# Will this change to a Trainium2 kernel pass its check?

The kernel runs 3 model parts in a row (loftr, wavlm, wan) on the 8 cores of one Trainium2 chip. It is written with Tile and Bass and kept as a source tree under src/, which a build step joins into one file. The check builds it, runs it in the instruction-level simulator with the race detector on, and compares the outputs with a reference. The source before the change passes.

## The change

~~~diff
--- a/src/common/vectors.py
+++ b/src/common/vectors.py
@@ -1,14 +1,17 @@
 from src.common.arena import Buf
 from src.common.types import BF16, F32
 from src.loftr.config import COLUMN_VECTORS as LOFTR
+from src.loftr.config import OWN_VECTORS
 from src.wan.config import COLUMN_VECTORS as WAN
 from src.wavlm.config import COLUMN_VECTORS as WAVLM
-BANKS = {"first": LOFTR, "later": WAVLM + WAN}
+BANKS = {"first": LOFTR, "own": OWN_VECTORS, "later": WAVLM + WAN}
 SIZES = {name: sum(e[1] for e in entries) for name, entries in BANKS.items()}
 BUFS = [
     Buf("vec.rows_first", (128,), BF16, "start", "start"),
+    Buf("vec.rows_own", (128,), BF16, "start", "start"),
     Buf("vec.rows_later", (128,), BF16, "start", "loftr.down"),
     Buf("vec.cols_first", (SIZES["first"],), F32, "start", "loftr.up"),
+    Buf("vec.cols_own", (SIZES["own"],), F32, "start", "loftr.up"),
     Buf("vec.cols_later", (SIZES["later"],), F32, "start", "wan.end"),
 ]
 class Vectors:
--- a/src/loftr/attention.py
+++ b/src/loftr/attention.py
@@ -56,60 +56,61 @@
         root = k.sbuf("loftr.root")[:, 0 : (hi - lo) * PART].rearrange("p (t m) -> p t m", m=PART)
         k.nc.scalar.activation(root, total, ACT.Ln, bias=k.consts.value(FLOOR))
         k.nc.scalar.activation(root, root, ACT.Exp, scale=-1.0)
-        out = self.mix[:].rearrange("p s (j t) -> p t (s j)", t=TILES)[:, lo:hi, :]
-        k.nc.vector.tensor_tensor(out, mix, root, ALU.mult)
+        out = self.mix[:].rearrange("p s (t j) -> p t s j", t=TILES)[:, lo:hi, :, :]
+        k.nc.vector.tensor_tensor(out, *(x.rearrange("p t (s j) -> p t s j", s=8) for x in (mix, root)), ALU.mult)
 def heads(k):
     q = Qkv(k)
-    dve, pool = k.nc.vector, k.nc.gpsimd
     q.moments(0)
     q.moments(1)
-    q.roots(0)
+    q.roots(0, 1)
+    k.vectors.turn("first")
+    q.moments(2)
+    q.roots(2)
+    q.scalar_moments(3)
+    q.normalize(0)
+    q.normalize(1)
+    q.turn(0)
+    q.moments(4)
+    q.roots(4)
+    q.columns(0)
+    q.normalize(2)
+    q.normalize(3)
+    q.normalize(4)
+    q.project(0, "k")
+    q.turn(1)
+    q.project(0, "qv")
     biases(k)
-    q.moments(2)
-    q.normalize(0, dve)
-    q.normalize(1, pool)
-    q.turn(0)
-    q.moments(3)
-    q.roots(1)
-    q.columns(0)
-    q.normalize(2, dve)
-    q.normalize(3, pool)
-    q.moments(4)
-    q.roots(2)
-    q.project(0)
-    q.turn(1)
     q.exponents(0, "k")
     q.exponents(0, "q")
-    q.normalize(4, dve)
     q.turn(2)
     q.store(0, "k")
     q.store(0, "q")
-    q.values(0)
     k.live["loftr.heads"] = q
 def attend(k):
     q, a = k.live["loftr.heads"], Attention(k)
     q.columns(1)
+    q.values(0)
     q.columns(2)
     a.key_rows(0)
     a.scores(0)
     q.project(1)
+    q.exponents(1, "k")
+    q.exponents(1, "q")
     a.states(0)
     q.project(2)
-    q.exponents(1, "k")
-    q.exponents(1, "q")
     q.store(1, "k")
     q.store(1, "q")
     q.values(1)
     a.values(0)
     a.key_rows(1)
     a.scores(1)
-    a.divide(0)
     q.exponents(2, "k")
     q.exponents(2, "q")
+    a.states(1)
+    a.divide(0)
     q.store(2, "k")
     q.store(2, "q")
     q.values(2)
-    a.states(1)
     a.values(1)
     a.scores(2)
     a.states(2)
--- a/src/loftr/config.py
+++ b/src/loftr/config.py
@@ -7,9 +7,10 @@
 EPS = 1e-5
 FLOOR = 1e-6
 COLUMN_VECTORS = (
-    ("loftr_g_a", 6, 128, None), ("loftr_b_a", 6, 128, None), ("loftr_b_q", 1, 128, own_heads), ("loftr_b_k", 1, 128, own_heads),
+    ("loftr_g_a", 6, 128, None), ("loftr_b_a", 6, 128, None),
     ("loftr_g_m", 6, 128, None), ("loftr_b_m", 6, 128, None), ("loftr_b_mup", 12, 128, None),
 )
+OWN_VECTORS = (("loftr_b_q", 1, 128, own_heads), ("loftr_b_k", 1, 128, own_heads))
 ROW_BIASES = ("b_o", "b_mdown")
 SHARDS = {}
 
--- a/src/loftr/load.py
+++ b/src/loftr/load.py
@@ -1,7 +1,7 @@
 from src.common.consts import causal_table
 from src.common.own import own_heads, own_tokens
 from src.common.stream import Load
-from src.common.types import PART
+from src.common.types import CHUNK, PART
 from src.loftr.config import ROW_BIASES, TILES
 LOADS = [
     *(Load(f"loftr.w_{name}", own=128) for name in "kqv"), Load("loftr.w_o"), Load("loftr.w_mup:0"), Load("loftr.w_mup:1"),
@@ -14,16 +14,17 @@
 def rows(k, batch):
     k.live["loftr.x"] = x = k.sbuf("loftr.x")
     for i in range(TILES):
-        batch.add(x, x[i::TILES, :], k.ins["loftr_x"][own_tokens(k.pids[batch.queue], i), :])
+        batch.add(x, x[CHUNK * i : CHUNK * i + CHUNK, :], k.ins["loftr_x"][own_tokens(k.pids[batch.queue], i), :])
 def small(k, batch):
     nc, t = k.nc, k.live
     t["loftr.rows"], t["loftr.causal"] = rows, mask = k.sbuf("loftr.rows"), k.sbuf("loftr.causal")
     nc.gpsimd.memset(rows[0:3, :], 0.0)
     for i, name in enumerate(ROW_BIASES):
         batch.add(rows, rows[i : i + 1, :], k.ins["loftr_" + name].rearrange("(o c) -> o c", o=1))
-    own = k.ins["loftr_b_v"].rearrange("(o c) -> o c", o=1)[:, own_heads(k.pids[batch.queue], 128)]
-    batch.add(rows, rows[2:3, 0:128], own)
     batch.add(mask, mask[:], nc.inline_tensor(causal_table(), name="loftr_causal")[:, :])
     t["loftr.v"] = v = k.sbuf("loftr.v")
     nc.gpsimd.memset(v[:], 1.0)
+def own(k, batch):
+    rows = k.live["loftr.rows"]
+    batch.add(rows, rows[2:3, 0:128], k.ins["loftr_b_v"].rearrange("(o c) -> o c", o=1)[:, own_heads(k.pids[batch.queue], 128)])
 
--- a/src/loftr/mlp.py
+++ b/src/loftr/mlp.py
@@ -1,4 +1,4 @@
-from src.common.exchange import ROWS, SLOTS
+from src.common.exchange import SLOTS
 from src.common.linear import accumulate, row_bias
 from src.common.norm import layer_stats, normalize
 from src.common.transpose import columns_with_gain, rows_to_columns
@@ -54,10 +54,10 @@
         for i in range(3):
             at = slice(384 * n + i * 128, 384 * n + (i + 1) * 128)
             nc.tensor.transpose(ps[:, i, :], y[:, at], k.consts.ident[0:TOKENS, 0:TOKENS])
-        of_block, out = (x.rearrange("p k (j t) -> p k j t", j=16) for x in (ps[:], yT[:, 3 * n : 3 * n + 3, :]))
-        nc.vector.tensor_copy(out, of_block[:, :, :, 0:4])
+        of_block = ps[:].rearrange("p k (t j) -> p k j t", j=16)[:, :, :, 0:4]
+        nc.vector.tensor_copy(yT[:, 3 * n : 3 * n + 3, :].rearrange("p k (j t) -> p k j t", j=16), of_block)
     k.exchange.send(0, SLOTS, yT[:].rearrange("p k t -> p (k t)"))
-    k.exchange.send(1, ROWS, y[:], sizes=dict(t=5, j=16))
+    k.exchange.send(1, dict(repeat="R (t j) c -> S (R j) t c"), y[:], sizes=dict(t=5, j=16))
     k.exchange.close()
 def output(k):
     k.nc.sync.dma_start(out=k.outs[0].rearrange("(t p) c -> p t c", p=128), in_=k.live["loftr.y_all"][:])
--- a/src/loftr/plan.py
+++ b/src/loftr/plan.py
@@ -12,6 +12,7 @@
     Buf("loftr.causal", (128,), BF16, "start", "loftr.attn"),
     Buf("loftr.x_all", (D,), BF16, "start", "loftr.attn", bufs=TILES),
     Buf("loftr.x", (D,), BF16, "start", "loftr.out", rows=TOKENS),
+    Buf("loftr.junk", (D,), BF16, "loftr.qkv", "loftr.qkv"),
     Buf("loftr.hT", (6, TILES * PART), BF16, "loftr.qkv", "loftr.attn"),
     Buf("loftr.e", (256,), F32, "loftr.qkv", "loftr.attn", bufs=4),
     Buf("loftr.qT", (TILES * PART,), BF16, "loftr.qkv", "loftr.attn"),
--- a/src/loftr/qkv.py
+++ b/src/loftr/qkv.py
@@ -20,13 +20,23 @@
         for n in range(2):
             nc.vector.bn_stats(raw[:, n, :], self.x[i][:, D // 2 * n : D // 2 * (n + 1)])
         nc.vector.bn_aggr(self.stat[g][0][:, i % 2, :], raw[:])
-    def roots(self, g):
-        n = GROUPS[g][1] - GROUPS[g][0]
-        mv, rstd = self.stat[g]
-        inverse_root(self.k, rstd[:, 0:n], mv[:, 0:n, 1], EPS)
-    def normalize(self, i, engine):
+    def roots(self, *tiles):
+        mv, rstd = self.stat[tiles[0] // 2]
+        at = slice(tiles[0] % 2, tiles[-1] % 2 + 1)
+        inverse_root(self.k, rstd[:, at], mv[:, at, 1], EPS)
+    def scalar_moments(self, i):
+        k, nc, x, junk = self.k, self.k.nc, self.x[i][:], self.k.sbuf("loftr.junk")
         mv, rstd = self.stat[i // 2]
-        normalize(self.k, self.x[i][:], self.x[i][:], mv[:, i % 2, 0:1], rstd[:, i % 2 : i % 2 + 1], engine)
+        mean, root = mv[:, i % 2, 0:1], rstd[:, i % 2 : i % 2 + 1]
+        sums, minus = k.small("loftr_sums", [128, 2]), k.small("loftr_minus", [128, 1])
+        nc.scalar.activation(junk[:], x, ACT.Copy, accum_out=sums[:, 0:1])
+        nc.scalar.activation(minus[:], sums[:, 0:1], ACT.Copy, scale=-1.0 / D)
+        nc.scalar.activation(mean, sums[:, 0:1], ACT.Copy, scale=1.0 / D)
+        nc.scalar.activation(junk[:], x, ACT.Square, bias=minus[:], accum_out=sums[:, 1:2])
+        inverse_root(k, root, sums[:, 1:2], EPS, 1.0 / D)
+    def normalize(self, i):
+        mv, rstd = self.stat[i // 2]
+        normalize(self.k, self.x[i][:], self.x[i][:], mv[:, i % 2, 0:1], rstd[:, i % 2 : i % 2 + 1])
     def turn(self, g):
         k, (lo, hi) = self.k, GROUPS[g]
         self.banks[g] = banks = [k.psum([128, 3, (hi - lo) * PART], BF16) for _ in range(2)]
@@ -44,17 +54,19 @@
                     nc.vector.tensor_scalar(out, bank[:, n, :], gain[:, at], bias[:, at], op0=ALU.mult, op1=ALU.add)
                 else:
                     nc.scalar.activation(out, bank[:, n, :], ACT.Identity, bias=bias[:, at], scale=gain[:, at])
-    def project(self, g):
+    def project(self, g, names="kqv"):
         k, nc, t, (lo, hi) = self.k, self.k.nc, self.k.live, GROUPS[g]
-        if hi - lo == 1:
-            bank = k.psum([128, 3, PART])
-            views = bank[:, 0, :], bank[:, 1, :], bank[:, 2:3, :]
-        else:
-            views = k.psum([128, (hi - lo) * PART])[:], k.psum([128, (hi - lo) * PART])[:], k.psum([128, hi - lo, PART])[:]
-        self.ps |= {(g, name): view for name, view in zip("kqv", views)}
-        for name in "kq":
-            accumulate(nc, self.ps[g, name], [(t["loftr.w_" + name][:, f, :], self.hT[:, f, span(g)]) for f in range(6)])
-        for i in range(lo, hi):
+        if "k" in names:
+            if hi - lo == 1:
+                bank = k.psum([128, 3, PART])
+                views = bank[:, 0, :], bank[:, 1, :], bank[:, 2:3, :]
+            else:
+                views = k.psum([128, (hi - lo) * PART])[:], k.psum([128, (hi - lo) * PART])[:], k.psum([128, hi - lo, PART])[:]
+            self.ps |= {(g, name): view for name, view in zip("kqv", views)}
+        for name in names:
+            if name != "v":
+                accumulate(nc, self.ps[g, name], [(t["loftr.w_" + name][:, f, :], self.hT[:, f, span(g)]) for f in range(6)])
+        for i in range(lo, hi) if "v" in names else ():
             pairs = [(self.hT[:, f, i * PART : (i + 1) * PART], t["loftr.w_v"][:, f, :]) for f in range(6)]
             accumulate(nc, self.ps[g, "v"][:, i - lo, :], [row_bias(k, t["loftr.rows"], 3, 2, 0, 128, PART), *pairs])
     def exponents(self, g, name):
@@ -69,7 +81,7 @@
         out = self.k.live["loftr.v"][:, GROUPS[g][0] : GROUPS[g][1], :, 0:64]
         self.k.nc.scalar.copy(out, self.ps.pop((g, "v")).rearrange("p t (h c) -> p t h c", h=2))
 def biases(k):
-    k.vectors.turn("first")
+    k.vectors.turn("own")
     one = k.small("loftr_b1", [128, 2])
     k.live["loftr.b1"] = [one[:, 0:1], one[:, 1:2]]
     for n, name in enumerate("kq"):
--- a/src/schedule.py
+++ b/src/schedule.py
@@ -15,9 +15,9 @@
 LOGS, EXPS, GELU = "natural_log_exp_and_others", "exp_and_others", "gelu_apprx_tanh_and_others"
 WORK = {
     "start": (
-        loftr_load.tokens, batch("first", "scalar", ident, vectors_of("first"), loftr_load.small),
-        tables(LOGS), load("loftr.w_k", "loftr.w_q", "loftr.w_v"), batch("rows", "sync", loftr_load.rows),
-        load("loftr.w_o", "loftr.w_mup:0", "loftr.w_mup:1"),
+        loftr_load.tokens, tables(LOGS), batch("first", "scalar", ident, vectors_of("first"), loftr_load.small),
+        load("loftr.w_k"), batch("own", "sync", vectors_of("own"), loftr_load.own), load("loftr.w_q", "loftr.w_v", "loftr.w_o"),
+        batch("rows", "sync", loftr_load.rows), load("loftr.w_mup:0", "loftr.w_mup:1"),
         batch("later", "sync", vectors_of("later"), wavlm_load.small, other_tables, wan_load.small, wavlm_load.positions),
         opened("loftr.mix"), fill(4),
     ),
--- a/src/wavlm/out.py
+++ b/src/wavlm/out.py
@@ -8,7 +8,7 @@
     k.live["wavlm.x"] = x = k.sbuf("wavlm.x")
     for h, _ in halves.HALVES:
         for t in range(4):
-            k.nc.sync.dma_start(out=x[64 * h + t : 64 * h + 64 : 4, :], in_=k.live["loftr.y"][t::5, HALF * h : HALF * (h + 1)])
+            k.nc.sync.dma_start(out=x[64 * h + t : 64 * h + 64 : 4, :], in_=k.live["loftr.y"][16 * t : 16 * t + 16, HALF * h : HALF * (h + 1)])
 def out_projection(k):
     nc, t = k.nc, k.live
     t["wavlm.z"], t["wavlm.xn"] = z, xn = k.sbuf("wavlm.z"), k.sbuf("wavlm.xn")
~~~

## Review

The diff adds a third bank, "own", to BANKS and two buffers, vec.rows_own and vec.cols_own, in src/common/vectors.py, but shows no hunk in the class Vectors below them. How does that class load, transpose and slice a bank, and does anything there assume two banks or a fixed row count?

~~~text
$ cat -n src/common/vectors.py | sed -n '1,60p'
1	from src.common.arena import Buf
2	from src.common.types import BF16, F32
3	from src.loftr.config import COLUMN_VECTORS as LOFTR
4	from src.wan.config import COLUMN_VECTORS as WAN
5	from src.wavlm.config import COLUMN_VECTORS as WAVLM
6	BANKS = {"first": LOFTR, "later": WAVLM + WAN}
7	SIZES = {name: sum(e[1] for e in entries) for name, entries in BANKS.items()}
8	BUFS = [
9	    Buf("vec.rows_first", (128,), BF16, "start", "start"),
10	    Buf("vec.rows_later", (128,), BF16, "start", "loftr.down"),
11	    Buf("vec.cols_first", (SIZES["first"],), F32, "start", "loftr.up"),
12	    Buf("vec.cols_later", (SIZES["later"],), F32, "start", "wan.end"),
13	]
14	class Vectors:
15	    def __init__(self, k):
16	        self.k, self.at, self.banks = k, {}, {}
17	    def add(self, bank, batch):
18	        k = self.k
19	        self.banks[bank] = rows, cols = k.sbuf("vec.rows_" + bank), k.sbuf("vec.cols_" + bank)
20	        k.nc.vector.memset(rows[:], 0.0)
21	        at = 0
22	        for name, n, width, own in BANKS[bank]:
23	            src = k.ins[name]
24	            if len(src.shape) == 2:
25	                src = src.rearrange("o c -> (o c)")
26	            src = src.rearrange("(r p) -> r p", p=width)
27	            if own:
28	                src = src[own(k.pids[batch.queue], n), :]
29	            batch.add(rows, rows[at : at + n, 0:width], src)
30	            while name in self.at:
31	                name += "+"
32	            self.at[name] = (cols, at, n)
33	            at += n
34	    def turn(self, bank):
35	        nc, (rows, cols) = self.k.nc, self.banks.pop(bank)
36	        ps = self.k.psum([128, 128], BF16)
37	        nc.tensor.transpose(ps[:], rows[:], self.k.consts.ident)
38	        nc.vector.tensor_copy(cols[:], ps[:, 0 : SIZES[bank]])
39	    def tile(self, name):
40	        return self.at[name][0]
41	    def __getitem__(self, name):
42	        cols, at, n = self.at[name]
43	        return cols[:, at : at + n]
~~~

Vectors.add memsets a rows tile, batches rows into it, and turn at lines 34-38 reads that tile later; no line assumes two banks. The new vec.rows_own ends its life at "start" like vec.rows_first, while its turn moves later in heads. How does the Buf class imported from src/common/arena.py place buffers, and what do the two phase names and bufs mean for sharing bytes?

~~~text
$ cat -n src/common/arena.py | sed -n '1,75p'
1	import re
2	from dataclasses import dataclass
3	from src.common.stages import at
4	from src.common.types import F32, PART
5	SBUF_BYTES = 209_000
6	BANK = 2048
7	@dataclass(frozen=True)
8	class Buf:
9	    name: str
10	    shape: tuple
11	    dtype: object
12	    first: str
13	    last: str
14	    bufs: int = 1
15	    rows: int = PART
16	    @property
17	    def bytes(self):
18	        n = 4 if self.dtype == F32 else 2
19	        for d in self.shape:
20	            n *= d
21	        return -(-n // 32) * 32
22	    def meets(self, other):
23	        return at(self.first) <= at(other.last) and at(other.first) <= at(self.last)
24	def place(bufs):
25	    placed = []
26	    for b in sorted(bufs, key=lambda b: (-b.bytes * b.bufs, b.name)):
27	        size, low = b.bytes * b.bufs, 0
28	        for start, end, _ in sorted((s, e, o.name) for s, e, o in placed if b.meets(o)):
29	            if start - low >= size:
30	                break
31	            low = max(low, end)
32	        placed.append((low, low + size, b))
33	    top = max(e for _, e, _ in placed)
34	    assert top <= SBUF_BYTES, f"the plan needs {top} bytes of a partition"
35	    return {b.name: s for s, _, b in placed}, top
36	class Live(dict):
37	    def __init__(self, bufs):
38	        super().__init__()
39	        self.bufs, self.stage = bufs, "start"
40	    def __getitem__(self, name):
41	        b = self.bufs.get(name)
42	        assert b is None or at(b.first) <= at(self.stage) <= at(b.last), f"{name} in {self.stage}: planned for {b.first} ... {b.last}"
43	        return super().__getitem__(name)
44	class Arena:
45	    def __init__(self, tc, pool, psum, bufs):
46	        self.tc, self.pool, self.banks = tc, pool, psum
47	        self.bufs = {b.name: b for b in bufs}
48	        assert len(self.bufs) == len(bufs), "two buffers of one name"
49	        self.offsets, self.top = place(bufs)
50	        self.live = Live(self.bufs)
51	    def sbuf(self, name, rows=None):
52	        b = self.bufs[name]
53	        assert at(b.first) <= at(self.live.stage) <= at(b.last), f"{name} taken in {self.live.stage}: planned for {b.first} ... {b.last}"
54	        shape = [rows or b.rows, *b.shape]
55	        return self.pool.tile(shape, b.dtype, name=re.sub(r"\W", "_", name), tag=name, bufs=b.bufs, offset=self.offsets[name])
56	    def psum(self, shape, dtype=F32, kind="one"):
57	        return self.banks.tile(shape, dtype, name="ps_" + kind, tag=kind, **KINDS[kind])
58	KINDS = {"one": dict(offset=0, bufs=7), "warm": dict(offset=7 * BANK, bufs=1)}
~~~

arena.py lines 22-35 and 55 showed it: place lets two buffers share bytes when their stages do not meet, and sbuf passes that fixed offset. Hazards named: (a) vec.rows_own, planned "start" but read in turn inside heads, may lie under a loftr.qkv buffer written earlier, such as loftr.junk; (b) row orders; (c) queue order. Which sizes and stages does each Buf have?

~~~text
$ grep -rnE 'Buf\(|^TOKENS|^D =|^TILES|^D,' src
src/wan/config.py:2:D, HALF = 1536, 768
src/wan/config.py:3:TILES = 12
src/wan/config.py:5:TOKENS = 64
src/wan/plan.py:5:    Buf("wan.w_mod/b", (TILES, 768), BF16, "wavlm.mlp", "wan.attn"),
src/wan/plan.py:6:    Buf("wan.w_mod/a", (TILES, 384), BF16, "wavlm.qkv", "wavlm.gather"),
src/wan/plan.py:7:    Buf("wan.w_ck", (TILES, 256), BF16, "wavlm.qkv", "wan.values"),
src/wan/plan.py:8:    Buf("wan.w_cv", (TILES, 256), BF16, "wavlm.gather", "wan.attn"),
src/wan/plan.py:9:    Buf("wan.w_q", (TILES, 256), BF16, "wavlm.attn", "wan.values"),
src/wan/plan.py:10:    Buf("wan.w_k", (TILES, 256), BF16, "wavlm.attn", "wan.values"),
src/wan/plan.py:11:    Buf("wan.w_v", (TILES, 256), BF16, "wavlm.gather", "wan.v"),
src/wan/plan.py:12:    Buf("wan.w_o:0", (6, D), BF16, "wan.mod", "wan.out"),
src/wan/plan.py:13:    Buf("wan.w_o:1", (6, D), BF16, "wan.x", "wan.out"),
src/wan/plan.py:14:    Buf("wan.w_cq:0", (6, D), BF16, "wan.qk", "wan.queries"),
src/wan/plan.py:15:    Buf("wan.w_cq:1", (6, D), BF16, "wan.qk", "wan.queries"),
src/wan/plan.py:16:    Buf("wan.w_co:0", (6, D), BF16, "wan.gates", "wan.crossout"),
src/wan/plan.py:17:    Buf("wan.w_co:1", (6, D), BF16, "wan.gates", "wan.crossout"),
src/wan/plan.py:18:    Buf("wan.w_up", (TILES, HIDDEN), BF16, "wan.gates", "wan.up"),
src/wan/plan.py:19:    Buf("wan.w_down", (HTILES, D), BF16, "wan.gates", "wan.down"),
src/wan/plan.py:22:    Buf("wan.rows", (D,), BF16, "start", "wan.reduce"),
src/wan/plan.py:23:    Buf("wan.cos_in", (4, 64), BF16, "start", "loftr.down"),
src/wan/plan.py:24:    Buf("wan.sin_in", (4, 64), BF16, "start", "loftr.down"),
src/wan/plan.py:25:    Buf("wan.twice", (4, 64, 2), BF16, "start", "loftr.down", bufs=2),
src/wan/plan.py:26:    Buf("wan.cosT", (512,), BF16, "loftr.qkv", "wan.rope"),
src/wan/plan.py:27:    Buf("wan.sinT", (512,), BF16, "loftr.qkv", "wan.rope"),
src/wan/plan.py:28:    Buf("wan.mem", (2, D), BF16, "wavlm.qkv", "wan.values"),
src/wan/plan.py:29:    Buf("wan.memT", (TILES, MEMORY), BF16, "wavlm.attn", "wan.attn"),
src/wan/plan.py:30:    Buf("wan.silu", (TILES,), BF16, "wavlm.attn", "wan.values"),
src/wan/plan.py:31:    Buf("wan.mod_own/b", (6,), F32, "wan.values", "wan.queries"),
src/wan/plan.py:32:    Buf("wan.mod/b", (48,), F32, "wan.x", "wan.reduce"),
src/wan/plan.py:33:    Buf("wan.mod_own/a", (3,), F32, "wavlm.attn", "wan.mod"),
src/wan/plan.py:34:    Buf("wan.mod/a", (24,), F32, "wavlm.attn", "wan.reduce"),
src/wan/plan.py:35:    Buf("wan.gate2", (HALF,), F32, "wan.gates", "wan.out"),
src/wan/plan.py:36:    Buf("wan.gate5", (HALF,), F32, "wan.gates", "wan.reduce"),
src/wan/plan.py:37:    Buf("wan.ck", (2, MEMORY), BF16, "wavlm.gather", "wan.crossout"),
src/wan/plan.py:38:    Buf("wan.cv", (2, 256), BF16, "wan.memory", "wan.crossout"),
src/wan/plan.py:39:    Buf("wan.csq", (2, MEMORY), BF16, "wavlm.gather", "wan.values"),
src/wan/plan.py:40:    Buf("wan.cstat", (MEMORY,), F32, "wavlm.gather", "wan.attn"),
src/wan/plan.py:41:    Buf("wan.cstat_all", (MEMORY,), F32, "wavlm.mlp", "wan.attn"),
src/wan/plan.py:42:    Buf("wan.crk", (MEMORY,), F32, "wan.v", "wan.attn"),
src/wan/plan.py:43:    Buf("wan.ck_all", (8, 2, MEMORY), BF16, "wan.x", "wan.cross"),
(171 lines in all)
~~~

The list was cut at wan.plan; it showed wan.cosT and wan.sinT, 1024 bytes each, beginning in loftr.qkv, so buffers beginning there may share the bytes of vec.rows_own. Which other Buf entries across src touch "start" or "loftr.qkv", with what sizes?

~~~text
$ grep -rnE 'Buf\(.*"(start|loftr\.qkv|loftr\.attn|stage)"|for .* in .*Buf|^(TOKENS|TILES|D|D,.*|HIDDEN|HTILES|PART|CHUNK|GROUPS|STAGES|BUFS).*=' src
src/wan/config.py:2:D, HALF = 1536, 768
src/wan/config.py:3:TILES = 12
src/wan/config.py:5:TOKENS = 64
src/wan/config.py:7:HIDDEN, HTILE, HTILES = 560, 112, 5
src/wan/plan.py:22:    Buf("wan.rows", (D,), BF16, "start", "wan.reduce"),
src/wan/plan.py:23:    Buf("wan.cos_in", (4, 64), BF16, "start", "loftr.down"),
src/wan/plan.py:24:    Buf("wan.sin_in", (4, 64), BF16, "start", "loftr.down"),
src/wan/plan.py:25:    Buf("wan.twice", (4, 64, 2), BF16, "start", "loftr.down", bufs=2),
src/wan/plan.py:26:    Buf("wan.cosT", (512,), BF16, "loftr.qkv", "wan.rope"),
src/wan/plan.py:27:    Buf("wan.sinT", (512,), BF16, "loftr.qkv", "wan.rope"),
src/wan/plan.py:53:    Buf("wan.b_v", (256,), BF16, "start", "wan.values"),
src/wan/plan.py:104:BUFS = [*WEIGHTS, *EARLY, *SELF, *CROSS]
src/wan/mod.py:5:PARTS = {"a": (3, "wan_b_mod"), "b": (6, "wan_b_mod+")}
src/wavlm/config.py:2:D, HALF = 768, 384
src/wavlm/config.py:4:TOKENS = 64
src/wavlm/config.py:5:HIDDEN = 384
src/wavlm/plan.py:4:BUFS = [
src/wavlm/plan.py:5:    Buf("wavlm.w_q", (6, 128), BF16, "start", "wavlm.qkv"),
src/wavlm/plan.py:6:    Buf("wavlm.w_k", (6, 128), BF16, "start", "wavlm.qkv"),
src/wavlm/plan.py:7:    Buf("wavlm.w_v", (6, 128), BF16, "start", "wavlm.qkv"),
src/wavlm/plan.py:8:    Buf("wavlm.w_o", (6, D), BF16, "loftr.qkv", "wavlm.out"),
src/wavlm/plan.py:11:    Buf("wavlm.rows", (D,), BF16, "start", "wavlm.reduce"),
src/wavlm/plan.py:12:    Buf("wavlm.gains", (4, HALF), BF16, "loftr.qkv", "wavlm.end"),
src/wavlm/plan.py:13:    Buf("wavlm.pos", (2, 2, 256), BF16, "start", "wavlm.attn"),
src/wavlm/plan.py:15:    Buf("wavlm.hT", (8, 6 * TOKENS), BF16, "loftr.qkv", "wavlm.qkv"),
src/wavlm/plan.py:18:    Buf("wavlm.kp", (2, 512), BF16, "start", "wavlm.attn"),
src/common/stages.py:1:STAGES = (
src/common/warm.py:3:BUFS = [Buf("warm", (512,), BF16, "start", "wan.end")]
src/common/consts.py:7:BUFS = [
src/common/consts.py:8:    Buf("consts", (sum(COLUMNS.values()),), BF16, "start", "wan.end"),
src/common/consts.py:9:    Buf("ident", (128,), BF16, "start", "wan.end"),
src/common/consts.py:10:    Buf("ones", (128,), BF16, "start", "wan.end"),
src/common/consts.py:11:    Buf("const_values", (8,), F32, "start", "wan.end"),
src/common/consts.py:12:    Buf("ones32", (128,), F32, "start", "wan.attn"),
src/common/consts.py:13:    Buf("pair_mean", (128,), F32, "start", "wan.crossout"),
src/common/vectors.py:8:BUFS = [
src/common/vectors.py:9:    Buf("vec.rows_first", (128,), BF16, "start", "start"),
src/common/vectors.py:10:    Buf("vec.rows_later", (128,), BF16, "start", "loftr.down"),
src/common/vectors.py:11:    Buf("vec.cols_first", (SIZES["first"],), F32, "start", "loftr.up"),
src/common/vectors.py:12:    Buf("vec.cols_later", (SIZES["later"],), F32, "start", "wan.end"),
(70 lines in all)
~~~

Hazard (a) needs the stage in which heads runs and what runs before it. Which stage of src/schedule.py holds heads and attend?

~~~text
$ cat -n src/schedule.py | sed -n '1,65p'
1	from concourse import mybir
2	from src.common import consts, vectors, warm
3	from src.common.kernel import Kernel
4	from src.common.stages import STAGES
5	from src.common.steps import batch, close, fill, ident, load, opened, other_tables, step, tables, turn_vectors, vectors_of
6	from src.loftr import attention, load as loftr_load, mlp, plan as loftr_plan
7	from src.wan import attention as wan_attention, cross, enter, fold, load as wan_load, memory, mlp as wan_mlp, mod
8	from src.wan import out as wan_out, plan as wan_plan, qkv as wan_qkv, rope
9	from src.wavlm import attention as wavlm_attention, load as wavlm_load, mlp as wavlm_mlp, out as wavlm_out
10	from src.wavlm import plan as wavlm_plan, qkv as wavlm_qkv
11	PLAN = [*consts.BUFS, *warm.BUFS, *vectors.BUFS, *loftr_plan.BUFS, *wavlm_plan.BUFS, *wan_plan.BUFS]
12	LOADS = [*loftr_load.LOADS, *wavlm_load.LOADS, *wan_load.LOADS]
13	EXCHANGES = {**loftr_plan.EXCHANGES, **wavlm_plan.EXCHANGES, **wan_plan.EXCHANGES}
14	ORDERED = {getattr(mybir.EngineType, e) for e in ("SP", "PE", "DVE", "Activation")}
15	LOGS, EXPS, GELU = "natural_log_exp_and_others", "exp_and_others", "gelu_apprx_tanh_and_others"
16	WORK = {
17	    "start": (
18	        loftr_load.tokens, batch("first", "scalar", ident, vectors_of("first"), loftr_load.small),
19	        tables(LOGS), load("loftr.w_k", "loftr.w_q", "loftr.w_v"), batch("rows", "sync", loftr_load.rows),
20	        load("loftr.w_o", "loftr.w_mup:0", "loftr.w_mup:1"),
21	        batch("later", "sync", vectors_of("later"), wavlm_load.small, other_tables, wan_load.small, wavlm_load.positions),
22	        opened("loftr.mix"), fill(4),
23	    ),
24	    "loftr.qkv": (attention.heads,),
25	    "loftr.attn": (
26	        attention.attend, load("loftr.w_mdown:0", "loftr.w_mdown:1", "wavlm.w_q", "wavlm.w_k", "wavlm.w_v"),
27	        opened("loftr.y"), fill(2),
28	    ),
29	    "loftr.out": (mlp.out_projection, fill(1)),
30	    "loftr.up": (tables(GELU), mlp.up),
31	    "loftr.down": (mlp.down, tables(LOGS), opened("wavlm.mix"), turn_vectors, rope.tables, fill(1.5)),
32	    "wavlm.qkv": (load("wavlm.w_o", "wavlm.w_up", "wavlm.w_down", "wan.w_mod/a"), wavlm_out.load_residual, batch("gains", "sync", wavlm_load.gains), load("wan.w_ck"), wavlm_qkv.qkv),
33	    "wavlm.attn": (
34	        wavlm_attention.attend,
35	        opened("wavlm.h2"), fill(3),
36	    ),
37	    "wavlm.out": (wavlm_out.out_projection,),
38	    "wavlm.gather": (
39	        wavlm_out.gather_rows, close, batch("memory", "sync", wan_load.memory, gate="wavlm.h2"), load("wan.w_k", "wan.w_q", "wan.w_v"), mlp.output, opened("wavlm.parts"),
40	        wavlm_out.residual_rows, tables(EXPS), mod.silu, step(mod.modulation, "a"), tables(GELU), fill(4),
41	    ),
42	    "wavlm.mlp": (wavlm_mlp.mlp, step(mod.send, "a", 1), close, opened("wan.x"), tables(LOGS)),
43	    "wan.mod": (load("wan.w_mod/b"), memory.columns, memory.keys),
44	    "wan.memory": (),
45	    "wavlm.reduce": (wavlm_mlp.reduce, fill(0.5)),
46	    "wavlm.end": (),
47	    "wan.x": (fold.round_bias, step(mod.gain, 1), enter.enter, load("wan.w_o:0", "wan.w_o:1"), opened("wan.stats")),
48	    "wan.values": (fold.biases, step(fold.weights, "k"), step(fold.weights, "q"), step(mod.modulation, "b")),
49	    "wan.qk": (
50	        wan_qkv.rows_copy, step(fold.weights, "v"), step(wan_qkv.project, "k"), step(rope.send_stats, "stat_k", "cstat"), step(mod.send, "b", 2), close,
51	        opened("wan.stats_q", "b"), step(wan_qkv.project, "q"), step(rope.send_stats, "stat_q"), close, opened("wan.mix"),
52	        load("wan.w_cv", "wan.w_cq:0", "wan.w_cq:1"), enter.residual,
53	    ),
54	    "wan.v": (
55	        step(wan_qkv.values, (0,)), step(rope.turn, "q", 0), step(rope.turn, "q", 1), step(rope.turn, "k", 0), step(rope.turn, "k", 1),
56	        step(wan_qkv.values, (1,)), rope.key_scale, step(rope.scale_key, 0), step(rope.scale_key, 1), step(wan_qkv.values, (2,)),
57	    ),
58	    "wan.rope": (rope.query_scale,),
59	    "wan.attn": (wan_attention.attend, memory.scale_keys, memory.values),
60	    "wan.gates": (memory.send, close, load("wan.w_co:0", "wan.w_co:1", "wan.w_up", "wan.w_down"), opened("wan.h2"), mod.gates, step(mod.gain, 4)),
61	    "wan.out": (wan_out.out_projection, fill(1)),
62	    "wan.queries": (cross.queries, wan_out.out_residual, fill(1)),
63	    "wan.cross": (cross.cross,),
64	    "wan.crossout": (wan_out.cross_out, fill(0.5)),
65	    "wan.gather": (wan_out.gather_rows, enter.send_output, close, opened("wan.parts"), tables(GELU), fill(4)),
~~~

schedule.py line 24 showed heads running in stage loftr.qkv, after "start", so vec.rows_own is read past its planned life; the truncated list left out src/loftr/plan.py, which the diff gives the new loftr.junk. Which loftr buffers begin in loftr.qkv, which end in "start", and with what sizes do they enter the placement of vec.rows_own?

~~~text
$ cat -n src/loftr/plan.py | sed -n '1,60p'
1	from src.common.arena import Buf
2	from src.common.types import BF16, F32, PART
3	from src.loftr.config import D, HIDDEN, TILES, TOKENS
4	BUFS = [
5	    *(Buf(f"loftr.w_{name}", (6, 128), BF16, "start", "loftr.attn") for name in "qkv"),
6	    Buf("loftr.w_o", (6, D), BF16, "start", "loftr.out"),
7	    Buf("loftr.w_mup:0", (3, HIDDEN), BF16, "start", "loftr.up"),
8	    Buf("loftr.w_mup:1", (3, HIDDEN), BF16, "start", "loftr.up"),
9	    Buf("loftr.w_mdown:0", (6, D), BF16, "loftr.attn", "loftr.down"),
10	    Buf("loftr.w_mdown:1", (6, D), BF16, "loftr.attn", "loftr.down"),
11	    Buf("loftr.rows", (D,), BF16, "start", "loftr.down"),
12	    Buf("loftr.causal", (128,), BF16, "start", "loftr.attn"),
13	    Buf("loftr.x_all", (D,), BF16, "start", "loftr.attn", bufs=TILES),
14	    Buf("loftr.x", (D,), BF16, "start", "loftr.out", rows=TOKENS),
15	    Buf("loftr.hT", (6, TILES * PART), BF16, "loftr.qkv", "loftr.attn"),
16	    Buf("loftr.e", (256,), F32, "loftr.qkv", "loftr.attn", bufs=4),
17	    Buf("loftr.qT", (TILES * PART,), BF16, "loftr.qkv", "loftr.attn"),
18	    Buf("loftr.kT", (TILES * PART,), BF16, "loftr.qkv", "loftr.attn"),
19	    Buf("loftr.v", (TILES, 2, 65), BF16, "start", "loftr.attn"),
20	    Buf("loftr.k_rows", (4, 128), BF16, "loftr.qkv", "loftr.attn"),
21	    Buf("loftr.s", (2, TILES, 128), BF16, "loftr.qkv", "loftr.attn"),
22	    Buf("loftr.state", (2, 65), BF16, "loftr.qkv", "loftr.attn", bufs=2),
23	    Buf("loftr.root", (256,), F32, "loftr.qkv", "loftr.attn", bufs=2),
24	    Buf("loftr.mix", (8, TOKENS), BF16, "loftr.attn", "loftr.up"),
25	    Buf("loftr.mix_in", (8, TOKENS), BF16, "start", "loftr.out"),
26	    Buf("loftr.x2", (D,), F32, "loftr.out", "loftr.down", rows=TOKENS),
27	    Buf("loftr.x2n", (D,), BF16, "loftr.out", "loftr.up", rows=TOKENS),
28	    Buf("loftr.h2T", (6, TOKENS), BF16, "loftr.up", "loftr.up"),
29	    Buf("loftr.zh", (6, TOKENS), F32, "loftr.up", "loftr.up", bufs=2),
30	    Buf("loftr.hid", (12, TOKENS), BF16, "loftr.up", "loftr.down"),
31	    Buf("loftr.y", (D,), BF16, "loftr.down", "wavlm.attn", rows=TOKENS),
32	    Buf("loftr.yT", (6, 64), BF16, "loftr.down", "wavlm.attn"),
33	    Buf("loftr.y_all", (TILES, D), BF16, "loftr.qkv", "wavlm.gather"),
34	]
35	EXCHANGES = {"loftr.mix": ("loftr.mix_in",), "loftr.y": ("wavlm.hT", "loftr.y_all")}
~~~

The plan showed loftr.hT, loftr.e, loftr.qT, loftr.kT and loftr.y_all beginning in loftr.qkv, with sizes above 256 bytes, placed before vec.rows_own; overlap is possible. arena.py line 55 passes offset to pool.tile. What does the library do when a tile with an explicit offset overlaps an older tile of another tag still to be read: release, wait, or refuse?

~~~text
$ grep -rnE '(overlap|release).*(tile|tag|slot|offset)|(tile|tag|slot|offset).*(overlap|release)' docs
(library or docs, not printed)
~~~

The search pointed to docs/trainium-docs/programming-models/02-tile.md line 48: tiles with hand offsets may overlap, and Tile adds waits for a first write, the line being cut there. What does the whole paragraph say of reading the older tile after a newer overlapping tile was written: an error, a cycle or a bad read?

~~~text
$ cat -n docs/trainium-docs/programming-models/02-tile.md | sed -n '44,60p'
(library or docs, not printed)
~~~

The docs paragraph showed it: the first write of a newer overlapping tile waits for the older tile's last use; it names no error. The placement now decides: loftr.w_mdown begins in loftr.attn, so bytes free in "start" and loftr.qkv may hold vec.rows_own and loftr.junk together. Which Buf entries begin in a later loftr stage or end in these two, and what is loftr HIDDEN?

~~~text
$ grep -rnE 'Buf\(.*, "loftr\.[a-z]+", "|Buf\(.*"(start|loftr\.qkv)"(, [a-z=0-9A-Z]+)*\)|HIDDEN.*=|^ +"start"|^GROUPS|Buf\(f"|Buf\($' src
src/wan/config.py:7:HIDDEN, HTILE, HTILES = 560, 112, 5
src/wan/plan.py:26:    Buf("wan.cosT", (512,), BF16, "loftr.qkv", "wan.rope"),
src/wan/plan.py:27:    Buf("wan.sinT", (512,), BF16, "loftr.qkv", "wan.rope"),
src/wavlm/config.py:5:HIDDEN = 384
src/wavlm/plan.py:8:    Buf("wavlm.w_o", (6, D), BF16, "loftr.qkv", "wavlm.out"),
src/wavlm/plan.py:12:    Buf("wavlm.gains", (4, HALF), BF16, "loftr.qkv", "wavlm.end"),
src/wavlm/plan.py:15:    Buf("wavlm.hT", (8, 6 * TOKENS), BF16, "loftr.qkv", "wavlm.qkv"),
src/wavlm/plan.py:23:    Buf("wavlm.mix_all", (8, TOKENS), BF16, "loftr.down", "wavlm.out"),
src/schedule.py:17:    "start": (
src/common/stages.py:2:    "start", "loftr.qkv", "loftr.attn", "loftr.out", "loftr.up", "loftr.down",
src/common/vectors.py:9:    Buf("vec.rows_first", (128,), BF16, "start", "start"),
src/loftr/config.py:6:HIDDEN = 1536
src/loftr/plan.py:5:    *(Buf(f"loftr.w_{name}", (6, 128), BF16, "start", "loftr.attn") for name in "qkv"),
src/loftr/plan.py:9:    Buf("loftr.w_mdown:0", (6, D), BF16, "loftr.attn", "loftr.down"),
src/loftr/plan.py:10:    Buf("loftr.w_mdown:1", (6, D), BF16, "loftr.attn", "loftr.down"),
src/loftr/plan.py:15:    Buf("loftr.hT", (6, TILES * PART), BF16, "loftr.qkv", "loftr.attn"),
src/loftr/plan.py:16:    Buf("loftr.e", (256,), F32, "loftr.qkv", "loftr.attn", bufs=4),
src/loftr/plan.py:17:    Buf("loftr.qT", (TILES * PART,), BF16, "loftr.qkv", "loftr.attn"),
src/loftr/plan.py:18:    Buf("loftr.kT", (TILES * PART,), BF16, "loftr.qkv", "loftr.attn"),
src/loftr/plan.py:20:    Buf("loftr.k_rows", (4, 128), BF16, "loftr.qkv", "loftr.attn"),
src/loftr/plan.py:21:    Buf("loftr.s", (2, TILES, 128), BF16, "loftr.qkv", "loftr.attn"),
src/loftr/plan.py:22:    Buf("loftr.state", (2, 65), BF16, "loftr.qkv", "loftr.attn", bufs=2),
src/loftr/plan.py:23:    Buf("loftr.root", (256,), F32, "loftr.qkv", "loftr.attn", bufs=2),
src/loftr/plan.py:24:    Buf("loftr.mix", (8, TOKENS), BF16, "loftr.attn", "loftr.up"),
src/loftr/plan.py:26:    Buf("loftr.x2", (D,), F32, "loftr.out", "loftr.down", rows=TOKENS),
src/loftr/plan.py:27:    Buf("loftr.x2n", (D,), BF16, "loftr.out", "loftr.up", rows=TOKENS),
src/loftr/plan.py:28:    Buf("loftr.h2T", (6, TOKENS), BF16, "loftr.up", "loftr.up"),
src/loftr/plan.py:29:    Buf("loftr.zh", (6, TOKENS), F32, "loftr.up", "loftr.up", bufs=2),
src/loftr/plan.py:30:    Buf("loftr.hid", (12, TOKENS), BF16, "loftr.up", "loftr.down"),
src/loftr/plan.py:31:    Buf("loftr.y", (D,), BF16, "loftr.down", "wavlm.attn", rows=TOKENS),
src/loftr/plan.py:32:    Buf("loftr.yT", (6, 64), BF16, "loftr.down", "wavlm.attn"),
src/loftr/plan.py:33:    Buf("loftr.y_all", (TILES, D), BF16, "loftr.qkv", "wavlm.gather"),
src/loftr/qkv.py:5:GROUPS = ((0, 2), (2, 4), (4, 5))
~~~

The list showed HIDDEN 1536, no buffer but vec.rows_first living only in "start" and none living only in loftr.qkv, so loftr.junk and vec.rows_own may both fall on the bytes of loftr.w_mdown. In src/loftr/qkv.py, what do turn, columns, normalize and biases read, and on which engines?

~~~text
$ cat -n src/loftr/qkv.py | sed -n '1,80p'
1	from src.common.linear import accumulate, row_bias
2	from src.common.norm import inverse_root, normalize
3	from src.common.types import ACT, ALU, BF16, PART
4	from src.loftr.config import D, EPS
5	GROUPS = ((0, 2), (2, 4), (4, 5))
6	def span(g):
7	    lo, hi = GROUPS[g]
8	    return slice(lo * PART, hi * PART)
9	class Qkv:
10	    def __init__(self, k):
11	        t = k.live
12	        self.k, self.x, self.hT = k, t["loftr.x_all"], k.sbuf("loftr.hT")
13	        t["loftr.qT"], t["loftr.kT"] = k.sbuf("loftr.qT"), k.sbuf("loftr.kT")
14	        self.stat, self.banks, self.ps, self.e = {}, {}, {}, {}
15	    def moments(self, i):
16	        k, nc, g = self.k, self.k.nc, i // 2
17	        if i % 2 == 0:
18	            self.stat[g] = k.small("loftr_mv", [128, 2, nc.vector.BN_AGGR_DIM]), k.small("loftr_rstd", [128, 2])
19	        raw = k.small("loftr_raw", [128, 2, nc.vector.BN_STATS_DIM])
20	        for n in range(2):
21	            nc.vector.bn_stats(raw[:, n, :], self.x[i][:, D // 2 * n : D // 2 * (n + 1)])
22	        nc.vector.bn_aggr(self.stat[g][0][:, i % 2, :], raw[:])
23	    def roots(self, g):
24	        n = GROUPS[g][1] - GROUPS[g][0]
25	        mv, rstd = self.stat[g]
26	        inverse_root(self.k, rstd[:, 0:n], mv[:, 0:n, 1], EPS)
27	    def normalize(self, i, engine):
28	        mv, rstd = self.stat[i // 2]
29	        normalize(self.k, self.x[i][:], self.x[i][:], mv[:, i % 2, 0:1], rstd[:, i % 2 : i % 2 + 1], engine)
30	    def turn(self, g):
31	        k, (lo, hi) = self.k, GROUPS[g]
32	        self.banks[g] = banks = [k.psum([128, 3, (hi - lo) * PART], BF16) for _ in range(2)]
33	        for i in range(lo, hi):
34	            at = slice((i - lo) * PART, (i - lo + 1) * PART)
35	            for f in range(6):
36	                k.nc.tensor.transpose(banks[f // 3][:, f % 3, at], self.x[i][:, f * 128 : (f + 1) * 128], k.consts.ident)
37	    def columns(self, g):
38	        k, nc = self.k, self.k.nc
39	        gain, bias = k.vectors["loftr_g_a"], k.vectors["loftr_b_a"]
40	        for b, bank in enumerate(self.banks.pop(g)):
41	            for n in range(3):
42	                at, out = slice(3 * b + n, 3 * b + n + 1), self.hT[:, 3 * b + n, span(g)]
43	                if b == 1:
44	                    nc.vector.tensor_scalar(out, bank[:, n, :], gain[:, at], bias[:, at], op0=ALU.mult, op1=ALU.add)
45	                else:
46	                    nc.scalar.activation(out, bank[:, n, :], ACT.Identity, bias=bias[:, at], scale=gain[:, at])
47	    def project(self, g):
48	        k, nc, t, (lo, hi) = self.k, self.k.nc, self.k.live, GROUPS[g]
49	        if hi - lo == 1:
50	            bank = k.psum([128, 3, PART])
51	            views = bank[:, 0, :], bank[:, 1, :], bank[:, 2:3, :]
52	        else:
53	            views = k.psum([128, (hi - lo) * PART])[:], k.psum([128, (hi - lo) * PART])[:], k.psum([128, hi - lo, PART])[:]
54	        self.ps |= {(g, name): view for name, view in zip("kqv", views)}
55	        for name in "kq":
56	            accumulate(nc, self.ps[g, name], [(t["loftr.w_" + name][:, f, :], self.hT[:, f, span(g)]) for f in range(6)])
57	        for i in range(lo, hi):
58	            pairs = [(self.hT[:, f, i * PART : (i + 1) * PART], t["loftr.w_v"][:, f, :]) for f in range(6)]
59	            accumulate(nc, self.ps[g, "v"][:, i - lo, :], [row_bias(k, t["loftr.rows"], 3, 2, 0, 128, PART), *pairs])
60	    def exponents(self, g, name):
61	        nc, ps = self.k.nc, self.ps[g, name]
62	        self.e[g, name] = e = self.k.sbuf("loftr.e")[:, 0 : ps.shape[1]]
63	        nc.vector.tensor_scalar(e, ps, self.k.vectors["loftr_b_" + name], 0.0, op0=ALU.add, op1=ALU.min)
64	        nc.scalar.activation(e, e, ACT.Exp)
65	    def store(self, g, name):
66	        out, one = self.k.live[f"loftr.{name}T"][:, span(g)], self.k.live["loftr.b1"]["kq".index(name)]
67	        self.k.nc.vector.scalar_tensor_tensor(out, self.ps.pop((g, name)), one, self.e.pop((g, name)), op0=ALU.add, op1=ALU.max)
68	    def values(self, g):
69	        out = self.k.live["loftr.v"][:, GROUPS[g][0] : GROUPS[g][1], :, 0:64]
70	        self.k.nc.scalar.copy(out, self.ps.pop((g, "v")).rearrange("p t (h c) -> p t h c", h=2))
71	def biases(k):
72	    k.vectors.turn("first")
73	    one = k.small("loftr_b1", [128, 2])
74	    k.live["loftr.b1"] = [one[:, 0:1], one[:, 1:2]]
75	    for n, name in enumerate("kq"):
76	        k.nc.vector.tensor_scalar_add(one[:, n : n + 1], k.vectors["loftr_b_" + name], 1.0)
~~~

schedule.py line 14 printed ORDERED with the engines SP, PE, DVE and Activation. Where is ORDERED used?

~~~text
$ grep -rnE 'ORDERED|manual_schedule|tile_pool|sbuf_pool|psum_pool|vectors_of|def inverse_root|def normalize' src
src/schedule.py:5:from src.common.steps import batch, close, fill, ident, load, opened, other_tables, step, tables, turn_vectors, vectors_of
src/schedule.py:14:ORDERED = {getattr(mybir.EngineType, e) for e in ("SP", "PE", "DVE", "Activation")}
src/schedule.py:18:        loftr_load.tokens, batch("first", "scalar", ident, vectors_of("first"), loftr_load.small),
src/schedule.py:21:        batch("later", "sync", vectors_of("later"), wavlm_load.small, other_tables, wan_load.small, wavlm_load.positions),
src/schedule.py:76:        tc.sbuf_pool(name="arena", bufs=1) as pool,
src/schedule.py:77:        tc.sbuf_pool(name="scratch", bufs=2) as scratch,
src/schedule.py:78:        tc.psum_pool(name="banks", bufs=1) as psum,
src/schedule.py:79:        tc.manual_schedule(engines=ORDERED),
src/common/norm.py:2:def inverse_root(k, out, x, eps, scale=1.0):
src/common/norm.py:18:def normalize(k, out, x, mean, rstd, engine=None):
src/common/steps.py:24:def vectors_of(bank):
src/loftr/qkv.py:27:    def normalize(self, i, engine):
~~~

The greps showed manual_schedule with engines=ORDERED at schedule.py line 79, though not its meaning; qkv.py lines 30-36 showed turn on nc.tensor, reading x. 02-tile.md line 48 left open what follows when the older tile's last use stands behind the newer tile's first write. What do the docs say of cycles and program order under manual_schedule?

~~~text
$ grep -rnE 'manual_schedule|[Dd]eadlock|cycle of|circular' docs/trainium-docs/programming-models/02-tile.md
(library or docs, not printed)
~~~

The docs lines showed that inside the region each listed engine issues in written order, and that the compile stops if the slot wanted by one instruction is freed by nothing except an instruction written after it on its own engine. Carried over to an order that runs across engines: loftr.junk likely lies over vec.rows_own and must wait for its transpose, which stands on PE behind turn(1). Closed hazard: turn("first") stands ahead of scalar_moments(3). Open: token row order and batch queues. Does the check report a cycle?

## Verdict

1. The change adds vec.rows_own and loftr.junk, reads the bank "own" late in heads, and keeps the first bank's transpose ahead of tile 3's statistics.
2. Placement (arena.py 22-35) takes the lowest gap among buffers whose stages meet. vec.rows_own lives in "start", loftr.junk in loftr.qkv, so they may share bytes. The printed Buf lists show no older buffer ending in loftr.qkv and vec.rows_first ending in "start". loftr.w_mdown:0 begins in loftr.attn and, among the 9216-byte buffers, comes first by name, so likely lies at 0; buffers reaching loftr.attn stay off it.
3. loftr.junk, 768 x 2 = 1536 bytes, then likely lies at 0-1536; vec.rows_first at 0-256, vec.rows_own at 256-512.
4. Before, vec.rows_first was turned with no loftr.qkv-only buffer over it. Now turn("first") still precedes loftr.junk.
5. 02-tile.md 48 makes the junk write wait for the last use of vec.rows_own, the PE transpose in vectors.py 37.
6. In the new heads that transpose follows turn(1) on PE. turn(1) needs normalize(3), which needs the mean written on the scalar engine behind the junk write. schedule.py 79 keeps both orders, closing a cycle.
7. Still open: the row-order edits, the batch queues and PSUM slots. These weigh less, likely consistent.

Forecast: deadlock.

## The check

~~~text
tile_stack_loftr_wavlm_wan.py: 47 modules, 1870 lines
E   concourse.bass_interp.DeadlockException: Deadlock detected!
E   Tile loftr_junk_298 (needed by I-301, InstActivation from src/loftr/qkv.py:32) is waiting for a slot of tag 'loftr.junk' of pool 'arena' (bufs=1); live tiles on the bytes of that tag's free slots: vec_rows_own_157.
E   If tiles on the same bytes must be live at the same time, give one of them other bytes, for example with offset= or a larger ring window.
Core 0 deadlocked waiting for tile slot loftr_junk_298 (space=SB, bytes=196608, tag=Some("loftr.junk_arena_95")) in I-301
(cores stuck: [0]; every core's waits and its program are in check.log)
1 failed
~~~

## Finding the cause

The check answered that the build stops in a deadlock: loftr_junk_298 for I-301 at src/loftr/qkv.py:32 waits for bytes held by vec_rows_own_157. That agrees with the overlap read in arena.py, though the message prints no offsets. Does planning vec.rows_own through loftr.qkv, the stage in which biases turns it, remove the shared bytes and let the kernel pass?

The message names loftr_junk_298, needed by the activation at src/loftr/qkv.py:32, waiting for the bytes of the live tile vec_rows_own_157. The changed src/common/vectors.py plans vec.rows_own from "start" to "start", so place in arena.py lines 24-32 does not see it meet loftr.junk, which lives in loftr.qkv. The tile is last read by the PE transpose that biases reaches through turn("own") in heads. In written order that transpose follows turn(1), which needs normalize(3), which needs the mean and root that scalar_moments(3) computes behind its loftr.junk write. That write waits for the transpose, and manual_schedule in schedule.py line 79 keeps PE and Activation in written order. The planned end "start" in the new Buf line set it off.

~~~diff
--- a/src/common/vectors.py
+++ b/src/common/vectors.py
@@ -8,7 +8,7 @@
 SIZES = {name: sum(e[1] for e in entries) for name, entries in BANKS.items()}
 BUFS = [
     Buf("vec.rows_first", (128,), BF16, "start", "start"),
-    Buf("vec.rows_own", (128,), BF16, "start", "start"),
+    Buf("vec.rows_own", (128,), BF16, "start", "loftr.qkv"),
     Buf("vec.rows_later", (128,), BF16, "start", "loftr.down"),
     Buf("vec.cols_first", (SIZES["first"],), F32, "start", "loftr.up"),
     Buf("vec.cols_own", (SIZES["own"],), F32, "start", "loftr.up"),
~~~

The build likely gets past loftr.junk, since vec.rows_own and loftr.junk now meet in loftr.qkv and receive separate bytes, likely both inside the room of loftr.w_mdown. The run then likely passes; the token row order and the batch queues, which were not read to the end, are the remaining doubt.

~~~text
tile_stack_loftr_wavlm_wan.py: 47 modules, 1870 lines
Relative error of output 0 in the simulator: 3.005e-03
Relative error of output 1 in the simulator: 8.285e-03
Relative error of output 2 in the simulator: 7.938e-03
1 passed
~~~

## Why

In the changed src/common/vectors.py, vec.rows_own is planned for "start" alone, but biases has it transposed in loftr.qkv, so place in src/common/arena.py could give its bytes to loftr.junk. The build stopped with the loftr_junk activation of scalar_moments(3) waiting for the live vec_rows_own. That tile's transpose is written on PE behind turn(1), which reads what normalize(3) writes, and normalize(3) needs the mean computed after that activation: a cycle, with PE in ORDERED. Changing only the planned end to loftr.qkv made the check pass; the runs do not isolate each link.

In these runs, vec.rows_own failed where its transpose stood behind work that needed a write onto its bytes, and held once planned through the stage of that transpose; vec.rows_first, transposed past its planned stage ahead of any loftr.junk write, held.

Read before the verdict: src/common/vectors.py:1-60, src/common/arena.py:1-75, src/schedule.py:1-65, src/loftr/plan.py:1-60, docs/trainium-docs/programming-models/02-tile.md:44-60, src/loftr/qkv.py:1-80.
